# Will this change to a Trainium2 kernel pass its check?

The kernel runs 3 model parts in a row (w2v, aftf, olmo1) on the 8 cores of one Trainium2 chip. It is written with Tile and Bass and kept as a source tree under src/, which a build step joins into one file. The check builds it, runs it in the instruction-level simulator with the race detector on, and compares the outputs with a reference. The source before the change passes.

## The change

~~~diff
--- a/src/schedule.py
+++ b/src/schedule.py
@@ -45,7 +45,7 @@
         project.norm(K, A)
         project.columns(K, A)
         gather(K, "hA_d", "hA_s")
-        attend.steps(K, both, 5, rest)
+        attend.steps(K, both, 6, rest)
         tables.load(K, ACTF.Gelu_apprx_tanh)
         olmo1_load.cast(K)
         mlp.run(K, A, range(4), range(4), dve=False, loads=olmo1_load.gate_up(K, "up_h1") + aftf_load.early(K) + olmo1_load.gate_up(K, "gate_l0"))
@@ -55,7 +55,7 @@
         project.bias(K, A)
         mlp.run(K, A, downs=range(4, 8), dve=False)
         pA = scatter(K, "pA_d1", "pA_s1", later=True)
-        attend.steps(K, both, 6, rest, loads={4: aftf_load.late(K, 0)})
+        attend.steps(K, both, 4, rest, loads={2: aftf_load.late(K, 0)})
         pA()
     with exchange.round_of(K, 6, "mixB_d", "x1_d", "hB_d", "mix2_d", "h2_d0", "h2_d1"):
         scatter(K, "mixB_d", "mixB_s")
--- a/src/w2v/attend.py
+++ b/src/w2v/attend.py
@@ -28,12 +28,20 @@
         return not after or after[:2] != self.todo[i][:2]
     def at(self, i):
         return self.todo[i] if 0 <= i < len(self.todo) else None
+    def lag(self, j):
+        return 3 if self.todo[j] and self.todo[j][0].name == "A" else 2
+    def due(self, done, more):
+        while len(done) < len(self.todo) and len(done) <= self.i - self.lag(len(done)) - more:
+            yield len(done), self.todo[len(done)]
     def step(self, rest=None):
         K, s, i, n = self.K, self.s, self.i, len(self.todo)
-        if self.at(i - 4):
-            self.copied.append(copy(K, s, self.todo[i - 4], i - 4, *self.flipped[i - 4]))
-        elif 0 <= i - 4 < n:
-            self.copied.append(self.copied[-1])
+        mixes = []
+        for j, unit in self.due(self.copied, 1):
+            self.copied.append(copy(K, s, unit, j, *self.flipped[j]) if unit else self.copied[-1])
+            late = unit and unit[0].name == "B" and unit[1] == 0
+            mixes += [j] * (self.ends(j) and not late)
+        if self.ends(i - 4) and self.todo[i - 4][0].name == "B" and self.todo[i - 4][1] == 0:
+            mixes.append(i - 4)
         if rest:
             rest.go(s, i, 0)
         if self.at(i):
@@ -42,19 +50,17 @@
             self.exps.append(self.exps[-1])
         if rest:
             rest.go(s, i, 1)
-        if self.at(i - 3):
-            self.flipped.append(flip(K, s, i - 3, FLIPS[(i - 3) % 2], self.scaled[i - 3], self.copied[-2:-1]))
-        elif 0 <= i - 3 < n:
-            self.flipped.append((self.flipped[-1][0], FLIPS[(i - 3) % 2]))
+        for j, unit in self.due(self.flipped, 0):
+            bank = FLIPS[j % 2]
+            self.flipped.append(flip(K, s, j, bank, self.scaled[j], self.copied[max(j - 2, 0) : j - 1]) if unit else (self.flipped[-1][0], bank))
         if rest:
             rest.go(s, i, 2)
         if self.at(i - 1):
             self.scaled.append(scale(K, s, i - 1, self.exps[i - 1]))
         elif 0 <= i - 1 < n:
             self.scaled.append(self.scaled[-1])
-        for j, late in ((i - 5, True), (i - 4, False)):
-            if self.ends(j) and (self.todo[j][0].name == "B" and self.todo[j][1] == 0) == late:
-                self.mixed.append(mix(K, s, *self.todo[j][:2], self.copied[-2:], self.mixed[-1:]))
+        for j in mixes:
+            self.mixed.append(mix(K, s, *self.todo[j][:2], self.copied[j - 1 : j + 1], self.mixed[-1:]))
         self.i += 1
 def weigh(K, s, unit, i, pair_free, p_free):
     nc, a = K.nc, K.A
@@ -124,5 +130,6 @@
             attend.step(rest)
             if i in loads:
                 K.stream.put(K, s, loads[i], (s.pe, s.pe.n))
-    assert len(attend.copied) == len(attend.flipped) or attend.flipped[-1][1] in kept, "the transposes of a paused unit would be lost"
+    waiting = [bank for unit, (_, bank) in list(zip(attend.todo, attend.flipped))[len(attend.copied) :] if unit]
+    assert all(bank in kept for bank in waiting), "the transposes of a paused unit would be lost"
 
--- a/src/w2v/qkv.py
+++ b/src/w2v/qkv.py
@@ -39,7 +39,7 @@
     return cols.rearrange("p (i two) -> p i two", two=2)[:, :, odd]
 class Rest:
     CHUNKS = {2: (2, 1), 3: (2, 1), 4: (2, 1), 5: (2, 1), 8: (1, 1), 9: (1, 0), 12: (0, 1), 13: (0, 1), 14: (0, 1)}
-    WARM = {0: 3, 1: 7, 6: 2, 7: 2, 19: 4, 20: 3, 21: 3, 22: 3, 23: 2}
+    WARM = {0: 3, 1: 7, 6: 2, 7: 2, 20: 4, 21: 3, 22: 3, 23: 2}
     NEEDS = (5, 10, 11, 15)
     def __init__(self, K, loads):
         self.K, self.h0, self.h1, self.marks, self.loads = K, K.A["h0_0"], K.A["h0_1"], [], loads
~~~

## Review

The change rewrites step() in src/w2v/attend.py, moving flips and copies of the units of "B" one step earlier, while those of "A" keep their steps and the banks still alternate by parity. What do the current lines of step(), flip(), copy(), mix() and steps() show about FLIPS, kept banks and the order of calls?

~~~text
$ cat -n src/w2v/attend.py | sed -n '1,72p'
1	from src.common.section import section
2	from src.common.types import ACTF, ALU, AX
3	from src.w2v.config import BLOCK
4	from src.w2v.load import BV
5	def units(g, b):
6	    q0, n = g.spans[b]
7	    return [(g, b, e, q0 + 128 * i, 128 * i) for i in range(n // 128) for e in range(2)] + [(g, b, None, q0 + n - 64, n - 64)]
8	def pieces(g, b):
9	    q, end = g.spans[b][0], sum(g.spans[b])
10	    while q < end:
11	        stop = min(end, (q // 256 + 1) * 256)
12	        yield q - g.spans[b][0], q // 256, q % 256 // 32, (stop - q) // 32
13	        q = stop
14	FLIPS = (4, 6)
15	BREAK = 2
16	class Attend:
17	    def __init__(self, K, groups):
18	        self.K, self.s, self.i = K, None, 0
19	        first, second = ([u for b in range(2) for u in units(g, b)] for g in groups)
20	        self.todo = first + [None] * BREAK + second
21	        self.exps, self.scaled, self.flipped, self.copied, self.mixed = [], [], [], [], []
22	    def into(self, s):
23	        self.s = s
24	    def ends(self, i):
25	        if not 0 <= i < len(self.todo) or not self.todo[i]:
26	            return False
27	        after = self.todo[i + 1] if i + 1 < len(self.todo) else None
28	        return not after or after[:2] != self.todo[i][:2]
29	    def at(self, i):
30	        return self.todo[i] if 0 <= i < len(self.todo) else None
31	    def step(self, rest=None):
32	        K, s, i, n = self.K, self.s, self.i, len(self.todo)
33	        if self.at(i - 4):
34	            self.copied.append(copy(K, s, self.todo[i - 4], i - 4, *self.flipped[i - 4]))
35	        elif 0 <= i - 4 < n:
36	            self.copied.append(self.copied[-1])
37	        if rest:
38	            rest.go(s, i, 0)
39	        if self.at(i):
40	            self.exps.append(weigh(K, s, self.todo[i], i, self.exps[-2:-1], [m for m, _ in self.flipped[i - 4 : i - 3]]))
41	        elif i < n:
42	            self.exps.append(self.exps[-1])
43	        if rest:
44	            rest.go(s, i, 1)
45	        if self.at(i - 3):
46	            self.flipped.append(flip(K, s, i - 3, FLIPS[(i - 3) % 2], self.scaled[i - 3], self.copied[-2:-1]))
47	        elif 0 <= i - 3 < n:
48	            self.flipped.append((self.flipped[-1][0], FLIPS[(i - 3) % 2]))
49	        if rest:
50	            rest.go(s, i, 2)
51	        if self.at(i - 1):
52	            self.scaled.append(scale(K, s, i - 1, self.exps[i - 1]))
53	        elif 0 <= i - 1 < n:
54	            self.scaled.append(self.scaled[-1])
55	        for j, late in ((i - 5, True), (i - 4, False)):
56	            if self.ends(j) and (self.todo[j][0].name == "B" and self.todo[j][1] == 0) == late:
57	                self.mixed.append(mix(K, s, *self.todo[j][:2], self.copied[-2:], self.mixed[-1:]))
58	        self.i += 1
59	def weigh(K, s, unit, i, pair_free, p_free):
60	    nc, a = K.nc, K.A
61	    g, b, e, q0, _ = unit
62	    q, pair, p, att = a["q" + g.name], a.pair[i % 2], a[f"p{i % 4}"], a["att1"]
63	    st = att[:, i, :]
64	    s.pe.wait(*pair_free)
65	    for half in range(2):
66	        c = BLOCK * b + 320 * half
67	        for e1 in (0, 1) if e is None else (e,):
68	            rows, kT = slice(64 * e1, 64 * e1 + 64), a[f"kT{e1}"]
69	            out, cols = (pair[rows, half, 0:320], slice(q0, q0 + 64)) if e is None else (pair[:, half, 0:320], slice(q0, q0 + 128))
70	            step = nc.tensor.matmul(out, lhsT=q[:, cols], rhs=kT[:, c : c + 320], start=True, stop=True)
71	    s.dve.wait(s.pe.tick(step))
72	    top = s.dve.tick(nc.vector.tensor_reduce(out=st[:, 0:1], in_=pair[:, :, 0:320], axis=AX.XY, op=ALU.max, negate=True))
~~~

Lines 31 to 58 show step(): copies trail weigh by 4, flips by 3, scale by 1; lines 14 and 46 give banks 4 and 6 by parity. FLIPS handling inside flip(), copy(), mix() and steps() was not shown. What do they read, write, wait on and keep across a pause?

~~~text
$ cat -n src/w2v/attend.py | sed -n '73,130p'
73	    s.act.wait(top, *p_free)
74	    out = p[:, :].rearrange("p (h c) -> p h c", h=2)
75	    s.last(s.pe, q, a["kT0"], a["kT1"])
76	    s.last(s.act, pair, att, p)
77	    return s.act.tick(nc.scalar.activation(out=out, in_=pair[:, :, 0:320], func=ACTF.Exp, bias=st[:, 0:1], scale=1.0, accum_out=st[:, 1:2]))
78	def scale(K, s, i, ready):
79	    nc, p, att = K.nc, K.A[f"p{i % 4}"], K.A["att1"]
80	    st = att[:, i, :]
81	    s.dve.wait(ready)
82	    s.dve.wait(s.dve.tick(nc.vector.reciprocal(st[:, 2:3], st[:, 1:2])))
83	    s.last(s.dve, p, att)
84	    return s.dve.tick(nc.vector.tensor_scalar(out=p[:, :], in0=p[:, :], scalar1=st[:, 2:3], scalar2=None, op0=ALU.mult))
85	def flip(K, s, i, bank, ready, bank_free):
86	    nc, p, ps = K.nc, K.A[f"p{i % 4}"], K.A.half(bank)
87	    s.pe.wait(ready, *bank_free)
88	    for r in range(5):
89	        step = nc.tensor.transpose(ps[:, 128 * r : 128 * r + 128], p[:, 128 * r : 128 * r + 128], K.A["ident"][:, :])
90	    s.last(s.pe, p, K.A["ident"], K.A.pair[bank // 2])
91	    return s.pe.tick(step), bank
92	def copy(K, s, unit, i, ready, bank):
93	    nc, a = K.nc, K.A
94	    _, b, e, _, c = unit
95	    cols = a.half(bank)[:, 0:640].rearrange("p (r t) -> p r t", r=5)
96	    clock, put = (s.dve, nc.vector.tensor_copy) if i % 4 == 3 else (s.act, nc.scalar.copy)
97	    clock.wait(ready)
98	    for e1 in (0, 1) if e is None else (e,):
99	        pT, n = a[f"pT{2 * b + e1}"], 64 if e is None else 128
100	        step = put(pT[:, :, c : c + n], cols[:, :, 64 * e1 : 64 * e1 + 64] if e is None else cols)
101	        s.last(clock, pT, a.pair[bank // 2])
102	    return clock.tick(step)
103	def mix(K, s, g, b, ready, bank_free):
104	    nc, a, n = K.nc, K.A, g.spans[b][1]
105	    out, mixed = a.bank(5)[:, 0:n], a[f"mix{g.name}_s"]
106	    s.pe.wait(*ready, *bank_free)
107	    for r in range(5):
108	        for e in range(2):
109	            rows, pT = slice(64 * e, 64 * e + 64), a[f"pT{2 * b + e}"]
110	            step = nc.tensor.matmul(out[rows, :], lhsT=a["v"][:, 5 * b + r, rows], rhs=pT[:, r, 0:n], start=r == 0, stop=r == 4)
111	            s.last(s.pe, pT, a["v"])
112	    s.dve.wait(s.pe.tick(step))
113	    for c, h, s0, ns in pieces(g, b):
114	        dst, src = mixed[:, s0 : s0 + ns, 32 * h : 32 * h + 32], out[:, c : c + 32 * ns].rearrange("p (s i) -> p s i", i=32)
115	        step = nc.vector.tensor_scalar(out=dst, in0=src, scalar1=a["vec1"][:, BV : BV + 1], scalar2=None, op0=ALU.add)
116	    s.last(s.dve, mixed, a["vec1"], a.pair[2])
117	    return s.dve.tick(step)
118	def steps(K, attend, n, rest=None, kept=FLIPS[:1], head=None, loads={}):
119	    with section(K, f"attend{attend.i}") as s:
120	        if head:
121	            head(s)
122	        attend.into(s)
123	        for i in range(n):
124	            attend.step(rest)
125	            if i in loads:
126	                K.stream.put(K, s, loads[i], (s.pe, s.pe.n))
127	    assert len(attend.copied) == len(attend.flipped) or attend.flipped[-1][1] in kept, "the transposes of a paused unit would be lost"
~~~

The two hunks in src/schedule.py change the step counts 5 to 6 and 6 to 4. Which steps run in which section, with what kept banks and what work between them, and what total do the counts give?

~~~text
$ cat -n src/schedule.py | sed -n '1,80p'
1	from src.aftf import enter, mix, near
2	from src.aftf import groups as aftf_groups
3	from src.aftf import load as aftf_load
4	from src.aftf import plan as aftf_plan
5	from src.common import arena, consts, exchange, finish, mlp, project, stores, tables, warm
6	from src.common.context import Kernel
7	from src.common.types import ACTF
8	from src.olmo1 import down, gateup
9	from src.olmo1 import enter as olmo1_enter
10	from src.olmo1 import fold as olmo1_fold
11	from src.olmo1 import load as olmo1_load
12	from src.olmo1 import plan as olmo1_plan
13	from src.w2v import attend, load, qkv
14	from src.w2v import enter as w2v_enter
15	from src.w2v import config as w2v
16	from src.w2v import plan as w2v_plan
17	from src.w2v.groups import GROUP
18	PLAN = {**consts.PLAN, **w2v_plan.PLAN, **aftf_plan.PLAN, **olmo1_plan.PLAN}
19	def run(tc, ins, outs):
20	    nc = tc.nc
21	    with nc.sbuf_tensor("arena", [128, arena.SIZE // 4], arena.F32) as slab:
22	        K = Kernel(tc, ins, outs, arena.Arena(nc, slab, PLAN))
23	        with tc.manual_schedule():
24	            stages(K)
25	def stages(K):
26	    a, load_ = K.A, K.stream.issue
27	    A, B, (C, D), P = GROUP["A"], GROUP["B"], aftf_groups.STRIPES, aftf_groups.PROJECT
28	    load_(K, "first", load.first(K))
29	    load.entered(K)
30	    consts.make(K)
31	    qkv.zeros(K)
32	    load_(K, "late_rows", load.late_rows(K) + aftf_load.rows(K))
33	    K.read_rank()
34	    with exchange.round_of(K, 5, "h0_1", "mixA_d", "hA_d", "pA_d0", "pA_d1"):
35	        w2v_enter.rows_first(K)
36	        gather(K, "h0_1", "h0_s")
37	        both = attend.Attend(K, (w2v.A, w2v.B))
38	        rest = qkv.Rest(K, load.project(K) + load.kept(K) + load.up(K) + load.down(K) + load.after(K) + aftf_load.positions(K) + aftf_load.after(K) + olmo1_load.vectors(K))
39	        attend.steps(K, both, 12, rest, head=lambda s: w2v_enter.tiles(K, s))
40	        scatter(K, "mixA_d", "mixA_s")
41	        attend.steps(K, both, 3, rest, kept=attend.FLIPS, loads={0: olmo1_load.gate_up(K, "up_l0", "up_h0", "up_l1")})
42	        project.matmuls(K, A)
43	        project.statistics(K, A)
44	        aftf_load.columns(K)
45	        project.norm(K, A)
46	        project.columns(K, A)
47	        gather(K, "hA_d", "hA_s")
48	        attend.steps(K, both, 5, rest)
49	        tables.load(K, ACTF.Gelu_apprx_tanh)
50	        olmo1_load.cast(K)
51	        mlp.run(K, A, range(4), range(4), dve=False, loads=olmo1_load.gate_up(K, "up_h1") + aftf_load.early(K) + olmo1_load.gate_up(K, "gate_l0"))
52	        olmo1_fold.run(K, "up", 0)
53	        olmo1_fold.run(K, "up", 1)
54	        scatter(K, "pA_d0", "pA_s0")
55	        project.bias(K, A)
56	        mlp.run(K, A, downs=range(4, 8), dve=False)
57	        pA = scatter(K, "pA_d1", "pA_s1", later=True)
58	        attend.steps(K, both, 6, rest, loads={4: aftf_load.late(K, 0)})
59	        pA()
60	    with exchange.round_of(K, 6, "mixB_d", "x1_d", "hB_d", "mix2_d", "h2_d0", "h2_d1"):
61	        scatter(K, "mixB_d", "mixB_s")
62	        finish.run(K, A, ("stg2", 0))
63	        enter.run(K, a["yA"])
64	        project.columns(K, aftf_groups.ENTER)
65	        x1 = gather(K, "x1_d", "x1_s", later=True)
66	        enter.residual(K, a["yA"])
67	        project.matmuls(K, B)
68	        near.weigh(K)
69	        project.statistics(K, B)
70	        near.flip(K)
71	        project.norm(K, B)
72	        project.columns(K, B)
73	        x1()
74	        gather(K, "hB_d", "hB_s")
75	        project.bias(K, B)
76	        mix.run(K, olmo1_load.gate_up(K, "gate_h0"))
77	        scatter(K, "mix2_d", "mix2_s")
78	        olmo1_fold.run(K, "gate", 0)
79	        tables.load(K, ACTF.Gelu_apprx_tanh)
80	        mlp.run(K, B, (0, 1), loads=aftf_load.late(K, 1))
~~~

The four calls of attend.steps in src/schedule.py, lines 39, 41, 48 and 58, run 12, 3, 5 and 6 steps, and line 41 keeps both banks. The assertion at line 127 lets a section end with uncopied flips if the bank of the last one is in kept. How long are the spans of groups A and B, which fix the unit numbers?

~~~text
$ grep -rnE 'spans|Group\(|GROUP =|^A\b|^B\b|^A, B' src
src/w2v/config.py:10:    spans: tuple
src/w2v/config.py:17:A = Group("A", ((1, 2), (513, 2)), ((0, 320), (320, 192)))
src/w2v/config.py:18:B = Group("B", ((0, 2), (512, 2), (1024, 1)), ((0, 320), (320, 448)))
src/w2v/groups.py:10:GROUP = {"A": names(A, (5, 7)), "B": names(B, (4, 5))}
src/w2v/attend.py:6:    q0, n = g.spans[b]
src/w2v/attend.py:9:    q, end = g.spans[b][0], sum(g.spans[b])
src/w2v/attend.py:12:        yield q - g.spans[b][0], q // 256, q % 256 // 32, (stop - q) // 32
src/w2v/attend.py:104:    nc, a, n = K.nc, K.A, g.spans[b][1]
~~~

The diff edits the WARM table in class Rest of src/w2v/qkv.py, whose go() runs at three points of each step in src/w2v/attend.py lines 38, 44 and 50. Which engines, tiles and PSUM banks does Rest use by step number, and what does NEEDS decide?

~~~text
$ cat -n src/w2v/qkv.py | sed -n '1,80p'
1	from src.common import warm
2	from src.common.types import ACTF, ALU
3	from src.w2v.config import BLOCK
4	from src.w2v.load import BK, BQ
5	def features(K, ps, w, cols):
6	    for k in range(8):
7	        step = K.nc.tensor.matmul(ps, lhsT=K.A[w][:, k, :], rhs=cols(k), start=k == 0, stop=k == 7)
8	    return step
9	def values(K, ps, cols):
10	    for k in range(8):
11	        step = K.nc.tensor.matmul(ps, lhsT=cols(k), rhs=K.A["wv1"][:, k, :], start=k == 0, stop=k == 7)
12	    return step
13	def zeros(K):
14	    for e in range(2):
15	        K.nc.gpsimd.memset(K.A[f"kT{e}"][64 - 64 * e : 128 - 64 * e, :], 0.0)
16	def keys(K, s, clock, c, n, ps, full):
17	    nc = K.nc
18	    clock.wait(full)
19	    for e in range(2):
20	        kT, rows = K.A[f"kT{e}"], slice(64 * e, 64 * e + 64)
21	        out, bias = kT[rows, c : c + n], K.A["vec0"][rows, BK : BK + 1]
22	        if clock is s.act:
23	            step = nc.scalar.activation(out=out, in_=ps[rows, :], func=ACTF.Identity, bias=bias)
24	        else:
25	            step = nc.vector.tensor_scalar(out=out, in0=ps[rows, :], scalar1=bias, scalar2=None, op0=ALU.add)
26	        s.last(clock, kT, K.A["vec0"])
27	    return clock.tick(step)
28	def queries(K, s, g, c, n, ps, full):
29	    q, b = K.A["q" + g], K.A["vec0"][:, BQ : BQ + 1]
30	    s.dve.wait(full)
31	    s.last(s.dve, q, K.A["vec0"])
32	    return s.dve.tick(K.nc.vector.tensor_scalar(out=q[:, c : c + n], in0=ps, scalar1=b, scalar2=0.125, op0=ALU.add, op1=ALU.mult))
33	def valued(K, s, clock, t, n, ps, full):
34	    clock.wait(full)
35	    s.last(clock, K.A["v"])
36	    copy = K.nc.scalar.copy if clock is s.act else K.nc.vector.tensor_copy
37	    return clock.tick(copy(K.A["v"][:, t : t + n, :], ps.rearrange("p (t f) -> p t f", f=128)))
38	def parity(cols, odd):
39	    return cols.rearrange("p (i two) -> p i two", two=2)[:, :, odd]
40	class Rest:
41	    CHUNKS = {2: (2, 1), 3: (2, 1), 4: (2, 1), 5: (2, 1), 8: (1, 1), 9: (1, 0), 12: (0, 1), 13: (0, 1), 14: (0, 1)}
42	    WARM = {0: 3, 1: 7, 6: 2, 7: 2, 19: 4, 20: 3, 21: 3, 22: 3, 23: 2}
43	    NEEDS = (5, 10, 11, 15)
44	    def __init__(self, K, loads):
45	        self.K, self.h0, self.h1, self.marks, self.loads = K, K.A["h0_0"], K.A["h0_1"], [], loads
46	        self.free = {5: [], 7: []}
47	        self.pieces = self.all()
48	    def go(self, s, i, place):
49	        K, self.s = self.K, s
50	        n = self.CHUNKS.get(i, (0, 0))[place] if place < 2 else 0
51	        for _ in range(n):
52	            next(self.pieces)
53	        if not place and i in self.NEEDS:
54	            s.pe.wait(*self.marks)
55	        if place == 2 and i in self.WARM:
56	            bank = 7 if i > 5 else 5
57	            s.pe.wait(*self.free[bank])
58	            warm.matmuls(K, K.A.bank(bank), self.WARM[i])
59	            s.last(s.pe, K.A["ident"], K.A.pair[bank // 2])
60	    def project(self, bank, cols, w, tokens, by, block=1):
61	        ps = self.K.A.bank(bank)[:, cols]
62	        self.s.pe.wait(*self.free[bank])
63	        for k in range(8):
64	            step = self.K.nc.tensor.matmul(ps, lhsT=self.K.A[w][:, k, :], rhs=tokens(k), start=k == 0, stop=k == 7)
65	            if k < 7 and k % by == by - 1:
66	                yield
67	        self.full = self.s.pe.tick(step)
68	        self.s.last(self.s.pe, self.K.A[w], self.K.A[f"h0_{block}"])
69	    def ready(self, bank, mark):
70	        self.free[bank] = [mark]
71	        self.s.last(mark[0], self.K.A.pair[bank // 2])
72	        self.marks.append(mark)
73	    def all(self):
74	        K, h0, h1 = self.K, self.h0, self.h1
75	        first, rest = (lambda k: h1[:, :, 80 * k : 80 * k + 64]), (lambda k: h1[:, :, 80 * k + 64 : 80 * k + 80])
76	        five, seven = K.A.bank(5), K.A.bank(7)
77	        yield from self.project(7, slice(0, 512), "wk1", first, 2)
78	        K.stream.put(K, self.s, self.loads, self.full)
79	        self.ready(7, keys(K, self.s, self.s.act, BLOCK, 512, seven, self.full))
80	        yield
~~~

Spans (0,320),(320,192) and (0,320),(320,448) with lines 7 and 20 give A units 0 to 7, breaks 8 and 9, B units 10 to 21. Hazards: unit 12 now stays in bank 4 after step 14; unit 18 after step 20, with p0 live through the later work; section order of cross-pause waits. Where are p0 to p3, pT and bank lifetimes placed?

~~~text
$ grep -rnE '"p[0-3]?"|p\{|pT|"att1"|"mixB_s"|\.half\(|\.bank\(|\.pair|"ident"' src
src/olmo1/down.py:8:            ps = a.bank(2 * half + ch % 2)
src/olmo1/down.py:18:            s.free(clock.tick(copy(dst, ps.rearrange("p (n s t) -> p n s t", n=2, s=8))), out, a.pair[half])
src/olmo1/down.py:21:    ps = a.half(6)[:, 0:256]
src/olmo1/down.py:24:            step = nc.tensor.transpose(ps[:, 32 * n : 32 * n + 32], a["y2"][0:32, 128 * n : 128 * n + 128], a["ident"][0:32, 0:32])
src/olmo1/down.py:27:        s.last(s.pe, a["y2"], a["ident"])
src/olmo1/down.py:28:        s.last(s.act, a["y1T"], a.pair[3])
src/olmo1/down.py:31:    parts, res, yT, y, ident = a[f"p3_d{h}"], a["y1T"], a[f"y3T{h}"], a[f"y3_{h}"], a["ident"]
src/olmo1/down.py:34:        ps = a.bank(4)[:, 0 : 32 * tiles]
src/olmo1/down.py:43:            rows = a.half(6 + n0 // 8)[0:32, 0 : 128 * min(8, tiles - n0)]
src/olmo1/down.py:49:        s.last(s.dve, yT, a.pair[2])
src/olmo1/down.py:50:        s.last(s.act, y, a.pair[3])
src/olmo1/gateup.py:7:    with section(K, f"gateup{q}") as s:
src/olmo1/gateup.py:9:            ps, sg = a.pair[j], a[f"sg{j}"]
src/olmo1/gateup.py:24:            s.free(done, a.pair[j], sg)
src/olmo1/enter.py:19:            ps = a.half(4 + half)
src/olmo1/enter.py:21:                step = nc.tensor.transpose(ps[:, 32 * k : 32 * k + 32], x[:, :, 4 * half + k], a["ident"][0:32, 0:32])
src/olmo1/enter.py:25:            s.free(clock.tick(step), z3, a.pair[2])
src/olmo1/enter.py:26:        s.last(s.pe, z, a["ident"])
src/schedule.py:61:        scatter(K, "mixB_d", "mixB_s")
src/common/warm.py:3:    ident = K.A["ident"]
src/common/warm.py:9:        s.pe.tick(matmuls(K, K.A.bank(7), n))
src/common/warm.py:10:        s.last(s.pe, K.A["ident"], K.A.pair[3])
src/common/arena.py:23:        self.pair = [nc.alloc_psum_tensor(f"pair{i}", [128, 2, 512], F32) for i in range(PAIRS)]
src/common/arena.py:27:        return self.pair[i // 2][:, i % 2, :]
src/common/arena.py:29:        return self.pair[i // 2][:, i % 2, :].bitcast(BF16)
src/common/mlp.py:12:        return self.K.A.bank(6 + (self.i - 1) % 2)[:, 0:n]
src/common/mlp.py:28:            s.last(s.act, hid, a[p.vec], a.pair[3])
src/common/mlp.py:46:            s.last(e, out, a.pair[3])
src/common/project.py:9:            ps, cols = a.bank(bank)[0:T, :], slice(512 * half, 512 * half + 512)
src/common/project.py:17:            s.free(s.pe.tick(mm), a.pair[bank // 2])
src/common/project.py:24:            ps, cols = a.bank(bank), slice(512 * half, 512 * half + 512)
src/common/project.py:26:            s.last(s.dve, a.pair[bank // 2])
src/common/project.py:47:            ps, chunks = a.half(p.banks[half]), (range(5), range(5, 8))[half]
src/common/project.py:50:                step = nc.tensor.transpose(ps[:, T * i : T * i + T], x, a["ident"][p.at : p.at + T, p.at : p.at + T])
src/common/project.py:63:            s.last(clock, h, vec, a.pair[p.banks[half] // 2])
src/common/project.py:64:        s.last(s.pe, z, a["ident"])
src/common/consts.py:4:    "ident": (203 * KB, (128, 128), BF16, 0, 17),
src/common/consts.py:13:    nc, f, b = K.nc, K.A["ident_f"], K.A["ident"]
src/common/finish.py:4:    nc, a, T, ident = K.nc, K.A, p.T, K.A["ident"]
src/common/finish.py:10:            ps = a.bank(h)[:, 0 : 4 * T]
(111 lines in all)
~~~

The same open hazards stand: bank 4 against bank 6 after step 14, p0 after step 20, and waits across pauses. Line 119 of src/w2v/attend.py opens section(K, ...), imported at line 1 from src.common.section. How do entry, last(), tick() and wait() order a section with what came before?

~~~text
$ cat -n src/common/section.py | sed -n '1,70p'
1	from contextlib import contextmanager
2	ENGINES = ("tensor", "scalar", "vector", "gpsimd")
3	def whole(t):
4	    return t[tuple(slice(None) for _ in t.shape)]
5	class Clock:
6	    def __init__(self, section, engine, sem):
7	        self.section, self.engine, self.sem, self.n, self.seen = section, engine, sem, 0, {}
8	    def tick(self, step):
9	        step.then_inc(self.sem, 1)
10	        self.n += 1
11	        return self, self.n
12	    def wait(self, *marks):
13	        for clock, n in marks:
14	            if clock.section is self.section and self.seen.get(clock, 0) < n:
15	                self.seen[clock] = n
16	                self.engine.wait_ge(clock.sem, n)
17	class Section:
18	    def __init__(self, nc, sems, done):
19	        self.done, self.at_end, self.loads = done, {}, {}
20	        self.sp = Clock(self, nc.sync, None)
21	        self.clocks = [Clock(self, getattr(nc, e), sem) for e, sem in zip(ENGINES, sems)]
22	        self.pe, self.act, self.dve, self.pool = self.clocks
23	    def free(self, mark, *tensors):
24	        self.done.setdefault((mark[0].sem, mark[1]), []).extend(map(whole, tensors))
25	    def last(self, clock, *tensors):
26	        for t in tensors:
27	            self.at_end[clock, t.name] = t
28	    def close(self):
29	        for (clock, _), t in self.at_end.items():
30	            self.free((clock, clock.n), t)
31	        for c in self.clocks:
32	            if c.n:
33	                self.done.setdefault((c.sem, c.n), [])
34	@contextmanager
35	def section(K, name):
36	    done = {}
37	    with K.nc.named_scope(name), K.tc.tile_critical(name=name, done=done):
38	        s = Section(K.nc, K.sems, done)
39	        yield s
40	        s.close()
~~~

src/common/section.py lines 14 to 16 issue a wait only for marks of the same section, so cross-pause order rests on tile_critical and lines 23 to 33. Overlap of banks is open: line 47 of src/common/project.py uses p.banks, (5, 7) for A. Which banks do matmuls, statistics and columns touch while unit 12 waits?

~~~text
$ cat -n src/common/project.py | sed -n '1,66p'
1	from src.common import norms
2	from src.common.section import section
3	from src.common.types import ACTF, ALU
4	def matmuls(K, p, loads=()):
5	    nc, a, T = K.nc, K.A, p.T
6	    mix, ws = a[p.mix], [a[n] for n in p.w]
7	    with section(K, "project_" + p.x) as s:
8	        for half, bank in enumerate(p.halves):
9	            ps, cols = a.bank(bank)[0:T, :], slice(512 * half, 512 * half + 512)
10	            if p.bias_row:
11	                nc.tensor.matmul(ps, lhsT=a["ones"][0:1, 0:T], rhs=a[p.bias_row][0:1, cols], start=True, stop=False)
12	                s.last(s.pe, a["ones"], a[p.bias_row])
13	            for r in range(8):
14	                mm = nc.tensor.matmul(ps, lhsT=mix[:, r, :], rhs=ws[r * len(ws) // 8][:, r % (8 // len(ws)), cols], start=r == 0 and not p.bias_row, stop=r == 7)
15	                if half == r == 0:
16	                    K.stream.put(K, s, loads, s.pe.tick(mm))
17	            s.free(s.pe.tick(mm), a.pair[bank // 2])
18	        s.last(s.pe, mix, *ws)
19	def statistics(K, p):
20	    nc, a, T = K.nc, K.A, p.T
21	    x, xb, sc = a[p.x], a[p.xb], a[p.scratch][0:T, p.row, :]
22	    with section(K, "stats_" + p.x) as s:
23	        for half, bank in enumerate(p.halves):
24	            ps, cols = a.bank(bank), slice(512 * half, 512 * half + 512)
25	            s.dve.wait(s.dve.tick(nc.vector.tensor_tensor(out=x[:, cols], in0=xb[:, cols], in1=ps[0:T, :], op=ALU.add)))
26	            s.last(s.dve, a.pair[bank // 2])
27	            ready = s.dve.tick(nc.vector.bn_stats(out=sc[:, 2 + 6 * half : 8 + 6 * half], in_=x[:, cols]))
28	        norms.rstd(s, nc, sc, p.eps, a["power"][0:T, 0:1], norms.mean_var(s, nc, sc, ready))
29	        s.last(s.dve, x, xb)
30	        s.last(s.pool, a["power"], a[p.scratch])
31	def norm(K, p):
32	    nc, a, T = K.nc, K.A, p.T
33	    x, z, sc = a[p.x], a[p.z], a[p.scratch][0:T, p.row, :]
34	    with section(K, "norm_" + p.x) as s:
35	        s.dve.tick(norms.normalize(nc, z[0:T, :], x[:, :], sc))
36	        s.last(s.dve, x, z, a[p.scratch])
37	def bias(K, p):
38	    x, after = K.A[p.x], K.A[p.after]
39	    with section(K, "bias_" + p.x) as s:
40	        s.pool.tick(K.nc.gpsimd.tensor_tensor(out=x[:, :], in0=x[:, :], in1=after[0 : p.T, :], op=ALU.add))
41	        s.last(s.pool, x, after)
42	def columns(K, p, loads=()):
43	    nc, a, T = K.nc, K.A, p.T
44	    z, h, vec = a[p.z], a[p.h], a[p.vec]
45	    with section(K, "columns_" + p.h) as s:
46	        for half, clock in enumerate((s.dve, s.act)):
47	            ps, chunks = a.half(p.banks[half]), (range(5), range(5, 8))[half]
48	            for i, k in enumerate(chunks):
49	                x = z[p.at : p.at + T, :].rearrange("p (f k) -> p f k", k=8)[:, :, k]
50	                step = nc.tensor.transpose(ps[:, T * i : T * i + T], x, a["ident"][p.at : p.at + T, p.at : p.at + T])
51	            full = s.pe.tick(step)
52	            clock.wait(full)
53	            if half:
54	                K.stream.put(K, s, loads, full)
55	            for i, k in enumerate(chunks):
56	                g, b = vec[:, p.gain + k : p.gain + k + 1], vec[:, p.bias + k : p.bias + k + 1]
57	                out, in_ = h[:, k, :], ps[:, T * i : T * i + T]
58	                if half:
59	                    step = nc.scalar.activation(out=out, in_=in_, func=ACTF.Identity, bias=b, scale=g)
60	                else:
61	                    step = nc.vector.tensor_scalar(out=out, in0=in_, scalar1=g, scalar2=b, op0=ALU.mult, op1=ALU.add)
62	            clock.tick(step)
63	            s.last(clock, h, vec, a.pair[p.banks[half] // 2])
64	        s.last(s.pe, z, a["ident"])
~~~

The place of p0 to p3 and pT is still open; the earlier pattern was cut at 40 lines. Plans are joined at line 18 of src/schedule.py. What offsets, sizes and lifetimes does every plan give in KB, and what lies on p0, p3, pT2, pT3, q, kT and att1?

~~~text
$ grep -rnE '^ +(\*\*\{)?f?"[a-zA-Z0-9_{}]+": \(.*(KB|BF16|F32)' src/w2v
src/w2v/plan.py:4:    **{f"xt{t}": ((46 + 2 * t) * KB, (128, 1024), BF16, 0, 0) for t in range(5)},
src/w2v/plan.py:5:    "xe1": (56 * KB, (80, 1024), BF16, 0, 0),
src/w2v/plan.py:6:    "sq": (147 * KB + 512, (128, 4, 1024), BF16, 0, 0),
src/w2v/plan.py:7:    "h0_s": (58 * KB, (128, 8, 80), BF16, 0, 1),
src/w2v/plan.py:8:    "h0_0": (0, (128, 8, 640), BF16, 0, 2),
src/w2v/plan.py:9:    "h0_1": (10 * KB, (128, 8, 640), BF16, 0, 2),
src/w2v/plan.py:10:    "wq1": (121 * KB, (128, 8, 128), BF16, 0, 2),
src/w2v/plan.py:11:    "wk1": (123 * KB, (128, 8, 128), BF16, 0, 2),
src/w2v/plan.py:12:    "wv1": (125 * KB, (128, 8, 128), BF16, 0, 2),
src/w2v/plan.py:13:    "vT": (190 * KB, (128, 640), BF16, 1, 2),
src/w2v/plan.py:14:    "qA": (135 * KB, (128, 512), BF16, 0, 6),
src/w2v/plan.py:15:    "qB": (136 * KB, (128, 768), BF16, 0, 6),
src/w2v/plan.py:16:    "kT0": (137 * KB + 512, (128, 1280), BF16, 0, 6),
src/w2v/plan.py:17:    "kT1": (156 * KB + 256, (128, 1280), BF16, 0, 7),
src/w2v/plan.py:18:    "v": (140 * KB, (128, 10, 128), BF16, 0, 6),
src/w2v/plan.py:19:    "p0": (142 * KB + 512, (128, 640), BF16, 2, 6),
src/w2v/plan.py:20:    "p1": (142 * KB + 1792, (128, 640), BF16, 2, 6),
src/w2v/plan.py:21:    "p2": (142 * KB + 3072, (128, 640), BF16, 2, 6),
src/w2v/plan.py:22:    "p3": (142 * KB + 4352, (128, 640), BF16, 2, 6),
src/w2v/plan.py:23:    **{f"pT{i}": ((181 * KB, 147 * KB + 512)[i // 2] + 4480 * (i % 2), (128, 5, 448), BF16, 2, 6) for i in range(4)},
src/w2v/plan.py:24:    "wo1": (70 * KB, (128, 8, 1024), BF16, 0, 7),
src/w2v/plan.py:25:    "wup1": (86 * KB, (128, 8, 512), BF16, 0, 9),
src/w2v/plan.py:26:    "wdn1": (94 * KB, (128, 4, 1024), BF16, 0, 11),
src/w2v/plan.py:27:    "xA": (102 * KB, (64, 1024), F32, 0, 8),
src/w2v/plan.py:28:    "xB": (106 * KB, (96, 1024), F32, 0, 13),
src/w2v/plan.py:29:    "xAb": (110 * KB, (64, 1024), BF16, 0, 5),
src/w2v/plan.py:30:    "xBb": (195 * KB, (96, 1024), BF16, 0, 9),
src/w2v/plan.py:31:    "mixA_s": (114 * KB, (128, 8, 64), BF16, 2, 4),
src/w2v/plan.py:32:    "mixA_d": (115 * KB, (128, 8, 64), BF16, 0, 4),
src/w2v/plan.py:33:    "mixB_s": (116 * KB, (128, 8, 96), BF16, 3, 7),
src/w2v/plan.py:34:    "mixB_d": (117 * KB + 512, (128, 8, 96), BF16, 0, 7),
src/w2v/plan.py:35:    "hA_s": (121 * KB, (128, 8, 64), BF16, 4, 6),
src/w2v/plan.py:36:    "hB_s": (122 * KB, (128, 8, 96), BF16, 7, 9),
src/w2v/plan.py:37:    "hA_d": (127 * KB, (128, 8, 512), BF16, 0, 6),
src/w2v/plan.py:38:    "hB_d": (143 * KB, (128, 8, 768), BF16, 7, 9),
src/w2v/plan.py:39:    "hidA": (159 * KB, (128, 4, 512), BF16, 6, 6),
src/w2v/plan.py:40:    "hidB": (159 * KB, (128, 4, 768), BF16, 9, 11),
src/w2v/plan.py:41:    **{f"pA_s{h}": (165 * KB + 4096 * h, (128, 8, 256), BF16, 6, 7) for h in range(2)},
src/w2v/plan.py:42:    **{f"pA_d{h}": (173 * KB + 4096 * h, (128, 8, 256), BF16, 0, 8) for h in range(2)},
src/w2v/plan.py:43:    **{f"pB_s{h}": (181 * KB + 6144 * h, (128, 8, 384), BF16, 12, 13) for h in range(2)},
(53 lines in all)
~~~

The w2v plan holds p0 to p3 as (2, 6), pT0 to pT3 as (2, 6), in separate 1280-byte and 4480-byte slots, so p0 has the same lifetime as p1 to p3. src/common/project.py lines 8 and 47 take banks from p.halves and p.banks. Which numbers does A, printed as names(A, (5, 7)), give?

~~~text
$ cat -n src/w2v/groups.py | sed -n '1,20p'
1	from types import SimpleNamespace
2	from src.w2v.config import A, B, EPS
3	from src.w2v.load import BM, BUP, GM
4	def names(g, banks):
5	    n = g.name
6	    return SimpleNamespace(
7	        T=g.mine, mix=f"mix{n}_d", w=("wo1",), bias_row="bo1", halves=((0, 2), (6, 7))["AB".index(n)], xb=f"x{n}b", x="x" + n, z="zg", h=f"h{n}_s", scratch="stg1", row="AB".index(n), vec="vec1", gain=GM, bias=BM, eps=EPS,
8	        after="bd1", banks=banks, hd=f"h{n}_d", wup="wup1", hid="hid" + n, bup=BUP, wdn="wdn1", ps=f"p{n}_s", pd=f"p{n}_d", y="y" + n, at=0,
9	    )
10	GROUP = {"A": names(A, (5, 7)), "B": names(B, (4, 5))}
~~~

The number list of A is asked above. Unit 18 now waits in bank 4 during the work of lines 49 to 57 of src/schedule.py, the same bank that unit 16 held. Open too: what tile_critical's done map and its entry wait do for pair tensors across sections. What does lib or docs say of done and of entry?

~~~text
$ grep -rnE 'tile_critical|done\b.*(dict|map|sem)|def halves|halves' docs
(library or docs, not printed)
~~~

src/w2v/groups.py line 7 gives A halves (0, 2) and line 10 banks (5, 7), so line 9 and line 47 of src/common/project.py miss bank 4. What lib or docs say of done and of entry was not printed. Does aftf_load.columns, line 44 of src/schedule.py, touch bank 4 while unit 12 waits, and which tiles does late load?

~~~text
$ grep -rnE 'bank|half|pair|def |late|KB|tensor\.' src/aftf/load.py
7:def rows(K):
9:def columns(K):
12:        ps, c = a.bank(5)[:, 0:39], ROWS[0]["b_k"]
19:        s.last(s.dve, a["rows20"], a["bkrow"], a["vec2"], a.pair[2])
20:def after(K):
22:def positions(K):
24:def early(K):
26:def up(K):
28:def down(K):
30:def late(K, half):
31:    t, src = K.A["wo2" + "ab"[half]], K.ins["aftf_w_o"][512 * half : 512 * half + 512, :].rearrange("(k p) n -> p k n", p=128)
~~~

aftf_load.columns uses bank 5 (src/aftf/load.py line 12), so bank 4 is free of it while unit 12 waits. Line 31 shows late filling a tile wo2a or wo2b, whose offset was not printed, nor the entry rules of tile_critical. Does the changed kernel pass the check with these two points weighed as likely safe?

## Verdict

1. A units are 0 to 7, breaks 8 and 9, B units 10 to 21. B flips move from i-3 to i-2 and copies from i-4 to i-3; unit 21 is copied and mixed at step 24, so 12+3+6+4=25 steps suffice.
2. Bank reuse: flip j waited for copied[-2], which is copy j-2; now copied[j-2]. The slices for j=0 and 1 are empty. Scale i-2 is issued in step i-1, before its flip.
3. Mix 14 runs at step 18 after copies 13 and 14 (act). Copy 11 (dve) is issued at step 14, in an earlier section than flip 13 and mix 14, so no mark of it makes them wait (section.py line 14). Mix 21 waits for copies 20 and 21; flip 21 waited for dve copy 19.
4. After step 14 unit 12 waits in bank 4, formerly unit 11 in bank 6. project.py uses halves 0, 2 and banks 5, 7 (groups.py lines 7, 10); aftf/load.py line 12 uses bank 5. This weighs most and is safe.
5. After step 20 unit 18 waits in bank 4, as unit 16 did. mlp.py line 12 uses banks 6 and 7; the banks of olmo1_fold were not read. p0 to p3 share lifetime (2, 6).
6. Cross-section marks are dropped (section.py line 14).
7. The late load follows flip 21, now step 21+2=23; its offset is open, likely harmless. No engine cycle was found.

Forecast: passes.

## The check

~~~text
tile_stack_w2v_aftf_olmo1.py: 39 modules, 1456 lines
Relative error of output 0 in the simulator: 3.680e-03
Relative error of output 1 in the simulator: 4.888e-03
Relative error of output 2 in the simulator: 5.939e-03
1 passed
~~~

## What the pass rests on

The check passed, with relative errors from 3.680e-03 to 5.939e-03 on three outputs. That run did not show which wait protects the reused banks 4 and 6 now that B flips run one step earlier. What does the check report when flip() in src/w2v/attend.py waits for its scale alone?

From the third unit of a group on, flip j writes the bank that copy j-2 reads, and bank_free, now copied[max(j - 2, 0) : j - 1], holds that copy's mark. The remaining wait, for scale j on DVE, follows the Exp of unit j. For B, copy j-2 is issued at step j+1, after that Exp; when it runs on ACT nothing in that chain covers it. For A it comes at step j+2, also later. Without bank_free the PE transposes can overwrite bank 4 or 6 during the ACT read, a write-after-read race.

~~~diff
--- a/src/w2v/attend.py
+++ b/src/w2v/attend.py
@@ -90,7 +90,7 @@
     return s.dve.tick(nc.vector.tensor_scalar(out=p[:, :], in0=p[:, :], scalar1=st[:, 2:3], scalar2=None, op0=ALU.mult))
 def flip(K, s, i, bank, ready, bank_free):
     nc, p, ps = K.nc, K.A[f"p{i % 4}"], K.A.half(bank)
-    s.pe.wait(ready, *bank_free)
+    s.pe.wait(ready)
     for r in range(5):
         step = nc.tensor.transpose(ps[:, 128 * r : 128 * r + 128], p[:, 128 * r : 128 * r + 128], K.A["ident"][:, :])
     s.last(s.pe, p, K.A["ident"], K.A.pair[bank // 2])
~~~

data race: the race detector reports a RaceCondition on pair2 or pair3, between a PE transpose of flip() and an ACT copy of copy(), in section attend0.

~~~text
tile_stack_w2v_aftf_olmo1.py: 39 modules, 1456 lines
E   concourse.bass_interp.WorkerRaceCondition: Worker process crashed during simulation: 1 (exit code 1), 2 (exit code 1), 3 (exit code 1), 4 (exit code 1), 5 (exit code 1), 6 (exit code 1), 7 (exit code 1), 8 (exit code 1)
E   Worker 1 raised bass_rust.PsumBankConflict: PSUM bank conflict (core 0): PE WRITE(pair2) and the earlier Activation READ(pair2) both use PSUM bank 4, partitions 0-31, and nothing orders them: the earlier instruction is Activation instruction #45 and engine PE is only synchronized with Activation instructions through #44. Two engines may not access one 2048-byte PSUM bank within the same 32-partition quadrant at the same time, reads included and whether or not their bytes overlap (here partitions 0-127 on Activation and 0-127 on PE): the bank is one single-ported RAM per partition and the hardware does not arbitrate. On trn2 the NEFF runs to completion and NRT reports TRAINIUM_NC_ERROR_TYPE_PSUM_COLLISION (NRT_EXEC_COMPLETED_WITH_ERR, code 1004), a colliding read can return corrupted data and a colliding Activation or DVE write is mostly dropped; measured for every pairing of a PE write, an Activation read or write and a DVE read or write in one block, clean across quadrants and across banks. Order the two with a semaphore wait, or put them on different banks. (neuron-cc's schedul
E   Prior Instruction I-860 : ACT TensorCopy wait:S[steps_tensor]>=35 out=[dt.bfloat16@timed_kernel/pT0_122_set+128:[[2240, 128], [448, 5], [1, 128]]] in=[dt.bfloat16@pair2_set:[[2048, 128], [1, 640]]]  update:S[steps_scalar]++1 layer=timed_kernel/attend0
E   Current Instruction I-892 :  PE Matmult wait:S[steps_vector]>=60 out=[dt.bfloat16@pair2_set:[[2048, 128], [1, 128]]] in=[dt.bfloat16@timed_kernel/ident_94_set:[[128, 128], [1, 128]], dt.bfloat16@timed_kernel/p0_118_set:[[640, 128], [1, 128]]] start_tensor_calc=True stop_tensor_calc=True is_transpose=True tile_size=(128, 128) tile_position=(0, 0)  layer=timed_kernel/attend0
E   Prior READ AP: PhysicalAccessPattern(ap=[[2048, 128], [1, 640]], offset=0, dtype=dt.bfloat16, dynamic_ap_info=None, memref='pair2', memsetref='pair2_set', shape_register=None, bass_ap=None)
E   Current WRITE AP: PhysicalAccessPattern(ap=[[2048, 128], [1, 128]], offset=0, dtype=dt.bfloat16, dynamic_ap_info=None, memref='pair2', memsetref='pair2_set', shape_register=None, bass_ap=None)
E   Prior Instruction Traceback:
E     File "test_sim_stack_w2v_aftf_olmo1.py", line 1161, in test_tile_stack_w2v_aftf_olmo1
E       _rtest()
E     File "test_sim_stack_w2v_aftf_olmo1.py", line 867, in test_tile_stack_w2v_aftf_olmo1
E       _ret = tile_stack_w2v_aftf_olmo1_kernel(tc, ins, outs)
E     File "src/main.py:6, in tile_stack_w2v_aftf_olmo1_kernel
E       schedule__run(tc, ins, outs)
E     File "src/schedule.py:24, in schedule__run
E       schedule__stages(K)
E     File "src/schedule.py:39, in schedule__stages
E       w2v_attend__steps(K, both, 12, rest, head=lambda s: w2v_enter__tiles(K, s))
E     File "src/w2v/attend.py:130, in w2v_attend__steps
E       attend.step(rest)
E     File "src/w2v/attend.py:40, in step
E       self.copied.append(w2v_attend__copy(K, s, unit, j, *self.flipped[j]) if unit else self.copied[-1])
E     File "src/w2v/attend.py:106, in w2v_attend__copy
E       step = put(pT[:, :, c : c + n], cols[:, :, 64 * e1 : 64 * e1 + 64] if e is None else cols)
E   Current Instruction Traceback:
E     File "test_sim_stack_w2v_aftf_olmo1.py", line 1161, in test_tile_stack_w2v_aftf_olmo1
E       _rtest()
E     File "test_sim_stack_w2v_aftf_olmo1.py", line 867, in test_tile_stack_w2v_aftf_olmo1
E       _ret = tile_stack_w2v_aftf_olmo1_kernel(tc, ins, outs)
E     File "src/main.py:6, in tile_stack_w2v_aftf_olmo1_kernel
E       schedule__run(tc, ins, outs)
E     File "src/schedule.py:24, in schedule__run
E       schedule__stages(K)
E     File "src/schedule.py:39, in schedule__stages
E       w2v_attend__steps(K, both, 12, rest, head=lambda s: w2v_enter__tiles(K, s))
E     File "src/w2v/attend.py:130, in w2v_attend__steps
E       attend.step(rest)
E     File "src/w2v/attend.py:55, in step
E       self.flipped.append(w2v_attend__flip(K, s, j, bank, self.scaled[j], self.copied[max(j - 2, 0) : j - 1]) if unit else (self.flipped[-1][0], bank))
E     File "src/w2v/attend.py:95, in w2v_attend__flip
E       step = nc.tensor.transpose(ps[:, 128 * r : 128 * r + 128], p[:, 128 * r : 128 * r + 128], K.A["ident"][:, :])
E   (The other workers' errors are in this exception's `raised`, and on stderr.)
1 failed
~~~

## Why

In src/w2v/attend.py, from the third unit of a group on, flip j writes the bank, 4 or 6, that copy j-2 reads. flip() is given that copy's mark as bank_free; section.py line 14 lets a wait be issued only for marks of the same section. The changed kernel passed. With bank_free taken out of the wait it failed in attend0 with PsumBankConflict: nothing ordered PE's transpose of p0 into pair2, bank 4, after ACT's earlier copy from that bank to pT0. Both belong to units of A, whose lag stays 3, so the runs do not isolate the earlier flips of B, the banks held over pauses or the moved late load.

To carry away: in these runs the kernel passed with the scale and bank_free in flip()'s wait, and failed with the scale alone.

Read before the verdict: src/w2v/attend.py:1-72, src/w2v/attend.py:73-130, src/schedule.py:1-80, src/w2v/qkv.py:1-80, src/common/section.py:1-70, src/common/project.py:1-66, src/w2v/groups.py:1-20.
